# Will this change to a Trainium2 kernel pass its check?

The kernel runs 4 model parts in a row (eva02, gmlpl, whispd, pythia410) on the 8 cores of one Trainium2 chip. It is written with Tile and Bass and kept as a source tree under src/, which a build step joins into one file. The check builds it, runs it in the instruction-level simulator with the race detector on, and compares the outputs with a reference. The source before the change passes.

## The change

~~~diff
--- a/src/pythia410/cache.py
+++ b/src/pythia410/cache.py
@@ -21,9 +21,10 @@
             done.append(s.dve(nc.vector.tensor_copy(dst, ps)))
     s.keep(done, p.kt, *env.arena.homes(banks))
     return done
-def prepare(env, p):
+def clear(env, p):
+    env.nc.vector.memset(p.qd[:], 0.0)
+def tables(env, p):
     nc, n = env.nc, c.ROT
-    nc.gpsimd.memset(p.qd[:], 0.0)
     both = [c.B, 2, 2, n]
     nc.gpsimd.tensor_scalar(out=p.tab[:, :, 0:2, :], in0=p.cs[:].unsqueeze(2).to_broadcast(both), scalar1=0.125, scalar2=None, op0=Alu.mult)
     nc.gpsimd.tensor_copy(p.tab[:, :, 2:4, :], p.cs[:].unsqueeze(2).to_broadcast(both))
--- a/src/schedule.py
+++ b/src/schedule.py
@@ -88,6 +88,7 @@
         whisp.enter_rows(env, k, w, g.bout, 0)
         m.gather(w.y1[:], whisp.TO_ALL)
     whisp.source_turn(env, k, w)
+    wload.output_weights(env, w, stream, "o")
     with meet(env, "a", w.mg[:]) as m:
         whisp.self_attend(env, k, w)
         m.gather(w.mix[:], STATS)
@@ -96,7 +97,7 @@
     with meet(env, "b", eb.land[:]) as m:
         eva.down(env, k, e, "b", [0])
         whisp.source_values(env, k, w, range(3, 6))
-        wload.output_weights(env, w, stream)
+        wload.output_weights(env, w, stream, "co")
         eva.down(env, k, e, "b", [1, 2])
         m.scatter(eb.part[:], a=16)
     with meet(env, "a", w.pays[:], env.y1[0:2]) as m:
@@ -108,6 +109,7 @@
     with meet(env, "a", w.xn[:]) as m:
         whisp.join(env, k, w)
         m.gather(w.xn2[:], whisp.TO_ALL)
+    pcache.clear(env, q)
     with meet(env, "b", gb.rows[:], env.y0[2:5]) as m:
         eva.finish(env, k, e, "b", 1)
         gmlp.norm_rows(env, g, "b", eb.out)
@@ -133,7 +135,7 @@
         m.scatter(gb.part[:], a=16)
     pload.weights(env, q, stream)
     pload.values(env, q, stream)
-    pcache.prepare(env, q)
+    pcache.tables(env, q)
     pythia.turn_keys(env, k, q, CHUNKS[3:])
     with meet(env, "a", q.land[:, 0, :]) as m:
         pythia.tokens(env, k, q, w.y)
--- a/src/whispd/load.py
+++ b/src/whispd/load.py
@@ -16,8 +16,9 @@
         [(p.brow[i], p.brow[i][:], s("whispd_b_" + n).unsqueeze(0)) for i, n in enumerate(("o", "co", "down"))], after=after)
 def ffn_weights(env, p, stream, after=None):
     stream.load([(p.wup, p.wup[:], by_k(env, "up"))], [(p.wdown, p.wdown[:], by_k(env, "down"))], after=after)
-def output_weights(env, p, stream, after=None):
-    stream.load([(p.wo, p.wo[:], by_k(env, "o"))], [(p.wco, p.wco[:], by_k(env, "co"))], after=after)
+def output_weights(env, p, stream, name):
+    tile = {"o": p.wo, "co": p.wco}[name]
+    stream.load([(tile, tile[:], by_k(env, name))])
 def mask(env, p):
     nc = env.nc
     nc.gpsimd.memset(p.mask[:], 0.0)
~~~

## Review

The diff splits output_weights into an "o" load and a "co" load and moves the memset of p.qd from gpsimd to the vector engine at an earlier place. Which lines of src/ place, write or read wo, wco and qd, and which call output_weights or prepare?

~~~text
$ grep -rnE '\bwo\b|\bwco\b|\bqd\b|output_weights|pcache\.|prepare\(' src
src/schedule.py:99:        wload.output_weights(env, w, stream)
src/schedule.py:136:    pcache.prepare(env, q)
src/whispd/plan.py:31:        self.wo = t("w_wo", [128, c.KT, c.D])
src/whispd/plan.py:32:        self.wco = t("w_wco", [128, c.KT, c.D])
src/whispd/steps.py:45:        ticks = back(env, s, k, ps, c.T, p.mixt, p.wo, p.brow[0], [(k.ident[:c.T, :c.T], p.xb)], u)
src/whispd/steps.py:46:        s.keep(ticks[-1], p.mixt, p.wo, p.brow[0], p.xb, k.ones)
src/whispd/steps.py:63:        ticks = back(env, s, k, ps, c.OWN, p.cmixt, p.wco, p.brow[1], [(mine, p.hi), (mine, p.lo)], u)
src/whispd/steps.py:64:        s.keep(ticks[-1], p.cmixt, p.wco, p.brow[1], p.hi, p.lo, k.own[c.OWN], k.ones)
src/whispd/load.py:19:def output_weights(env, p, stream, after=None):
src/whispd/load.py:20:    stream.load([(p.wo, p.wo[:], by_k(env, "o"))], [(p.wco, p.wco[:], by_k(env, "co"))], after=after)
src/pythia410/output.py:31:    ticks = [s.pe(nc.tensor.matmul(ps[:, h, :], lhsT=p.mixt[:], rhs=p.wo[:, h * 512:(h + 1) * 512], start=False, stop=True)) for h in range(2)]
src/pythia410/output.py:36:    s.keep(ticks[1], p.hid, p.wdown, p.mixt, p.wo)
src/pythia410/plan.py:11:        self.qd = a["wave_a"].take("p_qd", [128, c.B, 2 * c.B])
src/pythia410/plan.py:16:        self.wo = t("p_wo", [128, c.D])
src/pythia410/attention.py:15:    flat, step = p.qd[:].rearrange("p b n -> p (b n)"), 2 * c.B + 1
src/pythia410/attention.py:31:        mm = nc.tensor.matmul(ps, lhsT=p.qd[:, b, :], rhs=p.kt[:, b, :], start=b == 0, stop=b == c.B - 1)
src/pythia410/attention.py:33:    s.keep(t, p.qd, p.kt)
src/pythia410/cache.py:24:def prepare(env, p):
src/pythia410/cache.py:26:    nc.gpsimd.memset(p.qd[:], 0.0)
src/pythia410/load.py:19:        [(p.wo, p.wo[:], s("pythia410_w_o"))],
src/eva02/plan.py:39:        self.wo = t("e_wo", [128, c.D])
src/eva02/attention.py:113:            mm = nc.tensor.matmul(ps[:, h, :], lhsT=w.mixt[:, i * 128:(i + 1) * 128], rhs=p.wo[:, h * 512:(h + 1) * 512], start=True, stop=True)
src/eva02/attention.py:120:        s.keep(t, w.mixt, p.wo)
src/eva02/load.py:13:    stream.load([(p.wo, p.wo[:], s("eva02_w_o"))], p.cols2.loads())
~~~

The grep showed wo and wco placed at src/whispd/plan.py lines 31 and 32, and qd taken from the region wave_a at src/pythia410/plan.py line 11. Which regions and neighbours does the whispd plan give wo and wco, and which of its tiles lie in wave_a?

~~~text
$ cat -n src/whispd/plan.py | sed -n '1,80p'
1	from src.common.arena import BF16, F32
2	from src.common.columns import Columns
3	from src.common.norm import NormBuffers
4	from src.whispd import config as c
5	class Plan:
6	    def __init__(self, env, k):
7	        a, s = env.arena, env.src
8	        t = a["side"].take
9	        self.wckv = t("w_wckv", [128, c.KT, 2, c.COLS])
10	        self.wqkv = t("w_wqkv", [128, c.KT, 3, c.COLS])
11	        self.wcq = t("w_wcq", [128, c.KT, c.COLS])
12	        self.wup = t("w_wup", [128, c.KT, c.FF])
13	        self.wdown = t("w_wdown", [128, c.FK, c.D])
14	        self.ckt = [t(f"w_ckt{g}", [n, c.SRC]) for g, (_, n) in enumerate(c.GROUPS)]
15	        self.cv = t("w_cv", [128, c.ST, c.COLS])
16	        self.bv = t("w_bv", [1, 2, c.COLS])
17	        self.brow = [t(f"w_brow{i}", [1, c.D]) for i in range(3)]
18	        self.mask = t("w_mask", [c.T, c.T])
19	        self.pay = t("w_pay", [c.T, c.PAY], F32)
20	        at = a["side"].at
21	        self.pd = t("w_pd", [c.T, c.D])
22	        self.y2own = t("w_y2own", [c.OWN, c.D])
23	        a["side"].rewind(at)
24	        self.hi = t("w_hi", [c.T, c.D])
25	        self.lo = t("w_lo", [c.T, c.D])
26	        at = a["side"].at
27	        self.mem = t("w_mem", [128, c.ST, c.D])
28	        self.memt = t("w_memt", [128, c.KT, c.SRC])
29	        end = a["side"].at
30	        a["side"].rewind(at)
31	        self.wo = t("w_wo", [128, c.KT, c.D])
32	        self.wco = t("w_wco", [128, c.KT, c.D])
33	        assert a["side"].at == end
34	        self.hid = t("w_hid", [128, c.FK, c.T])
35	        self.land = t("w_land", [c.T, 1, c.D])
36	        vec = [(n, s("whispd_" + n), 128) for n in ("g_a", "b_a", "g_c", "b_c", "g_m", "b_m", "b_up")]
37	        for n in ("b_q", "b_k", "b_cq", "b_ck"):
38	            vec += [(f"{n}{g}", env.ins["whispd_" + n][x:x + m], m) for g, (x, m) in enumerate(c.GROUPS)]
39	        self.cols = Columns(env, a["side"], "w", 6, vec)
40	        self.tokens(env, k)
41	    def tokens(self, env, k):
42	        zone = env.arena["main"]
43	        zone.rewind(env.main_free)
44	        t = zone.take
45	        at = zone.at
46	        self.mix = t("w_mix", [c.HALF, c.COLS])
47	        zone.rewind(at)
48	        self.pays = t("w_pays", [c.OWN, 8, c.PAY], F32)
49	        zone.rewind(at)
50	        self.x0 = t("w_x0", [c.OWN, c.D])
51	        self.y1 = t("w_y1", [c.OWN, c.D])
52	        self.xn2 = t("w_xn2", [c.OWN, c.D])
53	        at = zone.at
54	        self.y = t("w_y", [c.T, c.D])
55	        zone.rewind(at)
56	        self.xb = t("w_xb", [c.T, c.D])
57	        self.xn = t("w_xn", [c.T, c.D])
58	        self.ln = [NormBuffers(zone, f"w_ln{i}", n, c.D, k.power) for i, n in enumerate((c.T, c.T, c.OWN))]
59	        self.ht = t("w_ht", [128, c.KT, c.T])
60	        self.q = [t(f"w_q{g}", [n, c.T]) for g, (_, n) in enumerate(c.GROUPS)]
61	        self.kt = [t(f"w_kt{g}", [n, c.T]) for g, (_, n) in enumerate(c.GROUPS)]
62	        self.v = t("w_v", [c.T, c.COLS])
63	        self.neg = t("w_neg", [c.T, c.HEADS], F32)
64	        self.sum = t("w_sum", [c.T, c.HEADS], F32)
65	        self.p = t("w_p", [c.HALF, c.HEADS, c.T])
66	        self.pt = t("w_pt", [c.T, c.HEADS, c.HALF])
67	        self.mixt = t("w_mixt", [128, c.KT, c.T])
68	        self.cmixt = t("w_cmixt", [128, c.KT, c.OWN])
69	        self.oh = t("w_oh", [c.OWN, c.D])
70	        self.ol = t("w_ol", [c.OWN, c.D])
71	        self.fm = t("w_fm", [c.OWN, 4, 24], F32)
72	        zone = env.arena["wave_a"]
73	        t, start = zone.take, zone.at
74	        self.mg = t("w_mg", [c.HALF, 8, c.COLS])
75	        zone.rewind(start)
76	        self.cp = [t(f"w_cp{h}", [c.T, c.SRC]) for h in range(2)]
77	        zone.rewind(start)
78	        self.cmix = t("w_cmix", [c.OWN, 2, c.D])
79	        self.cpt = [t(f"w_cpt{h}", [128, c.ST, c.T]) for h in range(2)]
80	        zone.rewind(start)
~~~

What runs in schedule.py between the new and old places of the output_weights call, and around the new place of the qd clear?

~~~text
$ cat -n src/schedule.py | sed -n '38,117p'
38	    wload.source(env, w, stream)
39	    eva.project(env, k, e)
40	    eload.third(env, e, stream)
41	    with meet(env, "a", ea.land[:]) as m:
42	        eva.attend(env, pa)
43	        m.scatter(ea.part[:], a=16)
44	    k.select(env)
45	    with meet(env, "a", ea.rows[:]) as m:
46	        eva.attend(env, pb, 4)
47	        eva.own_rows(env, k, e, "a", pb)
48	        m.gather(ea.xn[:], SPREAD, a=16)
49	    with meet(env, "b", eb.land[:]) as m:
50	        eva.attend(env, pb)
51	        m.scatter(eb.part[:], a=16)
52	    eva.columns(env, k, e)
53	    with meet(env, "a", ea.st_all[:]) as m:
54	        eva.gate(env, k, e, "a")
55	        m.gather(ea.st_rows[:], STATS)
56	    gload.weights(env, g, stream, after=ea.ht)
57	    with meet(env, "b", eb.rows[:]) as m:
58	        eva.own_rows(env, k, e, "b", 2)
59	        m.gather(eb.xn[:], SPREAD, a=16)
60	    with meet(env, "a", ea.land[:]) as m:
61	        eva.down(env, k, e, "a", idle=4)
62	        m.scatter(ea.part[:], a=16)
63	    wload.attention_weights(env, w, stream, after=ea.mv)
64	    eva.gate(env, k, e, "b", [0])
65	    with meet(env, "a", ga.rows[:], env.y0[0:2]) as m:
66	        eva.finish(env, k, e, "a", 2)
67	        gmlp.norm_rows(env, g, "a", ea.out)
68	        m.gather(ga.xn[:], SPREAD, a=16)
69	        m.gather(ea.out[:], TO_DRAM, a=16)
70	    eva.gate(env, k, e, "b", [1])
71	    gmlp.ahead(env, k, g)
72	    with meet(env, "a", ga.st_all[:]) as m:
73	        gmlp.project_in(env, k, g, "a", main=False)
74	        m.gather(ga.st_rows[:], STATS)
75	    wload.ffn_weights(env, w, stream, after=ga.ht)
76	    wenter.residual_rows(env, w)
77	    eva.store(env, ea)
78	    gmlp.project_main(env, k, g, "a")
79	    with meet(env, "b", eb.st_all[:]) as m:
80	        eva.gate(env, k, e, "b", [2])
81	        m.gather(eb.st_rows[:], STATS)
82	    with meet(env, "a", w.land[:, 0, :], ga.land[:]) as m:
83	        gmlp.mix(env, k, g, "a")
84	        m.scatter(g.part3[:], whisp.TO_OWNERS, a=wc.OWN)
85	        gmlp.partials(env, k, g, "a")
86	        m.scatter(ga.part[:], a=16)
87	    with meet(env, "a", w.xb[:]) as m:
88	        whisp.enter_rows(env, k, w, g.bout, 0)
89	        m.gather(w.y1[:], whisp.TO_ALL)
90	    whisp.source_turn(env, k, w)
91	    with meet(env, "a", w.mg[:]) as m:
92	        whisp.self_attend(env, k, w)
93	        m.gather(w.mix[:], STATS)
94	    whisp.source_keys(env, k, w)
95	    whisp.source_values(env, k, w, range(3))
96	    with meet(env, "b", eb.land[:]) as m:
97	        eva.down(env, k, e, "b", [0])
98	        whisp.source_values(env, k, w, range(3, 6))
99	        wload.output_weights(env, w, stream)
100	        eva.down(env, k, e, "b", [1, 2])
101	        m.scatter(eb.part[:], a=16)
102	    with meet(env, "a", w.pays[:], env.y1[0:2]) as m:
103	        whisp.cross_attend(env, k, w)
104	        m.scatter(w.pay[:], "R (S a) n -> S a R n", a=wc.OWN)
105	        gmlp.finish(env, k, g, "a", ea.out, 1)
106	        m.gather(ga.out[:], TO_DRAM, a=16)
107	    gmlp.store(env, ga)
108	    with meet(env, "a", w.xn[:]) as m:
109	        whisp.join(env, k, w)
110	        m.gather(w.xn2[:], whisp.TO_ALL)
111	    with meet(env, "b", gb.rows[:], env.y0[2:5]) as m:
112	        eva.finish(env, k, e, "b", 1)
113	        gmlp.norm_rows(env, g, "b", eb.out)
114	        m.gather(gb.xn[:], SPREAD, a=16)
115	        m.gather(eb.out[:], TO_DRAM, a=16)
116	    pload.keys(env, q, stream, CHUNKS[:3], after=w.cmixt)
117	    with meet(env, "a", w.land[:, 0, :]) as m:
~~~

The plan answers the region question: src/whispd/plan.py line 30 rewinds side, so wo and wco (lines 31-32) reuse the bytes of mem and memt (lines 27-28), and mg, cp, cmix and cpt lie in wave_a (lines 72-79). Schedule line 90 runs source_turn just before the new "o" load. Hazards: H1 wo overwrites mem or memt before their last read; H2 the load's queue or slot order; H3 qd clears over live wave_a tiles; H4 the vector clear is unordered with a later writer or a reader of qd. Who reads and writes mem and memt, and when?

~~~text
$ cat -n src/whispd/steps.py | sed -n '1,70p'
1	from src.common.norm import row_norm
2	from src.common.own import sum_rows
3	from src.common.section import Section, wait
4	from src.common.warm import warm
5	from src.whispd import config as c
6	from src.whispd import cross_attention, enter, ffn, self_attention, source
7	from src.whispd.block import back, heads_t, norm_sum, turn
8	TO_OWNERS = "R (S a) n -> S (R a) n"
9	TO_ALL = "R a n -> S (R a) n"
10	def source_turn(env, k, p):
11	    pairs = env.arena.pairs
12	    with Section(env, "whisp_source_t") as s:
13	        t = p.cols.turn(env, k.ident, s)
14	        s.keep(t, pairs[3], p.cols.cols)
15	        done = source.turn_memory(env, s, p, k, (4, 5))
16	        s.keep(done[-2:], pairs[2])
17	        s.keep(done, p.memt)
18	def source_keys(env, k, p):
19	    with Section(env, "whisp_source_k") as s:
20	        s.keep(source.keys(env, s, p, (0, 1), None), p.cols.cols)
21	        s.keep(s.now("pe"), p.wckv, p.memt)
22	def source_values(env, k, p, tiles):
23	    with Section(env, "whisp_source_v") as s:
24	        source.values(env, s, p, k, (4, 5), tiles)
25	def enter_rows(env, k, p, bias, pair, idle=0):
26	    with Section(env, "whisp_enter") as s:
27	        warm(env, s, k, idle)
28	        enter.own_rows(env, s, p, k, bias, pair)
29	def self_attend(env, k, p, idle=0):
30	    with Section(env, "whisp_self") as s:
31	        warm(env, s, k, idle)
32	        warm(env, s, k, 14)
33	        t = row_norm(env, s, [p.ln[0]], [(p.xb[:], p.xn[:], None)], c.EPS)
34	        s.keep(t, p.xb)
35	        ready = turn(env, s, p, k, p.xn, p.ht, (4, 6), "g_a", "b_a", t)
36	        s.keep(ready, p.xn)
37	        got = self_attention.project(env, s, p, k, ready)
38	        self_attention.attend(env, s, p, k, *got)
39	def cross_attend(env, k, p, idle=0):
40	    a = env.arena
41	    with Section(env, "whisp_cross") as s:
42	        warm(env, s, k, idle)
43	        u = self_attention.turn_mix(env, s, p, k, 5)
44	        ps = a.pair(0, 384, c.T)
45	        ticks = back(env, s, k, ps, c.T, p.mixt, p.wo, p.brow[0], [(k.ident[:c.T, :c.T], p.xb)], u)
46	        s.keep(ticks[-1], p.mixt, p.wo, p.brow[0], p.xb, k.ones)
47	        warm(env, s, k, 14)
48	        t, low = norm_sum(env, s, p.ln[1], ps, ticks, p.hi, p.lo, p.xn)
49	        ready = turn(env, s, p, k, p.xn, p.ht, (4, 6), "g_c", "b_c", t)
50	        s.keep(ready, p.xn)
51	        qs = heads_t(env, s, p, p.q, p.wcq, p.ht, (2, 3), "b_cq", 0.125, ready=ready)
52	        s.keep(s.now("pe"), p.wcq, p.ht)
53	        cross_attention.attend(env, s, p, k, [qs, low])
54	def join(env, k, p, idle=0):
55	    a = env.arena
56	    with Section(env, "whisp_join") as s:
57	        warm(env, s, k, idle)
58	        warm(env, s, k, 12)
59	        t = cross_attention.join(env, s, p)
60	        u = cross_attention.turn_mix(env, s, p, k, 4, t)
61	        ps = a.pair(0, 384, c.OWN)
62	        mine = k.own[c.OWN][:]
63	        ticks = back(env, s, k, ps, c.OWN, p.cmixt, p.wco, p.brow[1], [(mine, p.hi), (mine, p.lo)], u)
64	        s.keep(ticks[-1], p.cmixt, p.wco, p.brow[1], p.hi, p.lo, k.own[c.OWN], k.ones)
65	        warm(env, s, k, 14)
66	        t, low = norm_sum(env, s, p.ln[2], ps, ticks, p.oh, p.ol, p.xn2)
67	        s.keep(t, p.xn2)
68	        s.keep(low, a.pairs[0])
69	def feed_forward(env, k, p, idle=0):
70	    with Section(env, "whisp_ffn") as s:
~~~

H1 rests on sizes and on whoever touches mem, and H3 on the tiles in wave_a and their span, from src/whispd/plan.py lines 27-33 and 72-80. What values do KT, ST, SRC, T and D have, which lines touch mem and memt, and where are wave_a, keep, homes and the stream's load defined?

~~~text
$ grep -rnE '\bmemt?\b|wave_a|def (keep|homes|load|take|rewind|tokens)\b|^(KT|ST|SRC|T|D|OWN|B|HALF|COLS|FK)\b.*=|^class ' src
src/gmlpl/config.py:2:D = 768
src/gmlpl/config.py:3:KT = D // 128
src/gmlpl/config.py:11:OWN = 32
src/gmlpl/plan.py:6:class Plan:
src/gmlpl/plan.py:28:        self.part3 = a["wave_a"].take("g_part3", [96, c.D])
src/gmlpl/plan.py:29:class Wave:
src/schedule.py:26:ZONES = (("const", 1792), ("front", 43520), ("main", 22528), ("wave_a", 33856), ("wave_b", 44288), ("side", 58496), ("link", 8192))
src/common/norm.py:10:class NormBuffers:
src/common/section.py:3:class Line:
src/common/section.py:26:class Section:
src/common/section.py:54:    def keep(self, ticks, *tensors):
src/common/arena.py:7:class Zone:
src/common/arena.py:10:    def take(self, name, shape, dtype=BF16):
src/common/arena.py:20:    def rewind(self, to=None):
src/common/arena.py:22:class Arena:
src/common/arena.py:38:    def homes(self, banks):
src/common/stream.py:2:class Stream:
src/common/stream.py:8:    def load(self, *groups, queue="sp", after=None):
src/common/constants.py:5:class Constants:
src/common/columns.py:3:class Columns:
src/common/columns.py:21:    def load(self, env):
src/common/env.py:7:class Env:
src/common/exchange.py:6:class Meeting:
src/whispd/config.py:3:D = 768
src/whispd/config.py:4:KT = D // 128
src/whispd/config.py:5:T = 96
src/whispd/config.py:6:HALF = 48
src/whispd/config.py:7:OWN = 12
src/whispd/config.py:10:COLS = HEADS * HD
src/whispd/config.py:12:SRC = 768
src/whispd/config.py:13:ST = SRC // 128
src/whispd/config.py:15:FK = FF // 128
src/whispd/source.py:11:            tr = nc.tensor.transpose(ps[:, i * 128:(i + 1) * 128], p.mem[:, i, kt * 128:(kt + 1) * 128], k.ident[:])
src/whispd/source.py:15:            done.append(s.act(nc.scalar.copy(p.memt[:, kt, :], ps)))
src/whispd/source.py:18:            done.append(s.dve(nc.vector.tensor_copy(p.memt[:, kt, :], ps)))
src/whispd/source.py:19:    s.keep(t, p.mem, k.ident)
src/whispd/source.py:29:                mm = nc.tensor.matmul(ps[:, h, :], lhsT=p.wckv[:, kt, 0, x:x + m], rhs=p.memt[:, kt, h * 384:(h + 1) * 384], start=kt == 0, stop=kt == c.KT - 1)
src/whispd/source.py:42:            mm = nc.tensor.matmul(ps, lhsT=p.memt[:, kt, i * 128:(i + 1) * 128], rhs=p.wckv[:, kt, 1, :], start=False, stop=kt == c.KT - 1)
src/whispd/source.py:46:    s.keep(t, p.memt, p.wckv, k.ones, p.bv)
src/whispd/plan.py:5:class Plan:
(72 lines in all)
~~~

H1: with KT, ST equal to 768 // 128 and D and SRC equal to 768, src/whispd/plan.py lines 27-32 give mem and wo the same shape and start, so wo covers mem and wco covers memt. src/whispd/source.py line 19 keeps mem after the turn; lines 29 and 42 read memt, and line 46 keeps it. This goes to the stream behind load: how does src/common/stream.py issue, order and count one group against two?

~~~text
$ cat -n src/common/stream.py | sed -n '1,50p'
1	RING = 12
2	class Stream:
3	    def __init__(self, env, ring=RING):
4	        self.env = env
5	        self.sems = [env.tc.alloc_semaphore(f"load_{i}") for i in range(ring)]
6	        self.next = 0
7	        self.queues = {"sp": env.nc.sync, "act": env.nc.scalar}
8	    def load(self, *groups, queue="sp", after=None):
9	        issue = self.queues[queue]
10	        done = {}
11	        with self.env.tc.tile_critical(name="load", done=done):
12	            if after is not None:
13	                issue.keepalive_nop([issue.lower_ap(after[:])])
14	            for group in groups:
15	                sem = self.sems[self.next % len(self.sems)]
16	                self.next += 1
17	                count = 0
18	                for _, out, src in group:
19	                    issue.dma_start(out=out, in_=src).then_inc(sem, 16)
20	                    count += 16
21	                done[(sem, count)] = list({id(t): t[:] for t, _, _ in group}.values())
22	                if after is not None:
23	                    done[(sem, count)].append(after[:])
24	                    after = None
~~~

H1 also rests on what keep does for mem, which the grep placed at src/common/section.py line 54. What does a Section's keep attach to a tensor, and how does a later access outside the section become ordered after it?

~~~text
$ cat -n src/common/section.py | sed -n '1,80p'
1	from collections import namedtuple
2	Tick = namedtuple("Tick", "line n")
3	class Line:
4	    def __init__(self, tc, name, step=1):
5	        self.sem, self.step, self.n = tc.alloc_semaphore(name), step, 0
6	    def mark(self, inst):
7	        inst.then_inc(self.sem, self.step)
8	        self.n += self.step
9	        return Tick(self, self.n)
10	    @property
11	    def now(self):
12	        return Tick(self, self.n)
13	def flat(ticks):
14	    for t in ticks:
15	        if isinstance(t, (list, tuple)) and not isinstance(t, Tick):
16	            yield from flat(t)
17	        elif t is not None:
18	            yield t
19	def wait(engine, *ticks):
20	    top = {}
21	    for t in flat(ticks):
22	        if t.n > top.get(t.line, 0):
23	            top[t.line] = t.n
24	    for line, n in top.items():
25	        engine.wait_ge(line.sem, n)
26	class Section:
27	    def __init__(self, env, name):
28	        self.env, self.name, self.done = env, name, {}
29	        self.lines, self.kept = env.lines, {}
30	    def __enter__(self):
31	        for line in self.lines.values():
32	            line.n = 0
33	        self.guard = self.env.tc.tile_critical(name=self.name, done=self.done)
34	        self.guard.__enter__()
35	        return self
36	    def __exit__(self, *error):
37	        if error[0] is None:
38	            for (_, line), (tensor, n) in self.kept.items():
39	                self.done.setdefault((line.sem, n), []).append(tensor[:])
40	            for line in self.lines.values():
41	                if line.n:
42	                    self.done.setdefault((line.sem, line.n), [])
43	        return self.guard.__exit__(*error)
44	    def pe(self, inst):
45	        return self.lines["pe"].mark(inst)
46	    def act(self, inst):
47	        return self.lines["act"].mark(inst)
48	    def dve(self, inst):
49	        return self.lines["dve"].mark(inst)
50	    def pool(self, inst):
51	        return self.lines["pool"].mark(inst)
52	    def now(self, name):
53	        return self.lines[name].now
54	    def keep(self, ticks, *tensors):
55	        for tick in flat([ticks]):
56	            for tensor in tensors:
57	                key = tensor.name, tick.line
58	                if tick.n > self.kept.get(key, (None, 0))[1]:
59	                    self.kept[key] = tensor, tick.n
~~~

H3: the capped grep left out the later files, so the wave_a list is incomplete; src/whispd/plan.py lines 72-80, src/gmlpl/plan.py line 28 and src/pythia410/plan.py line 11 are known. Which lines of src/ take from wave_a or rewind, and which build a plan?

~~~text
$ grep -rnE 'wave_a|wave_\{|"wave|\.rewind\(|Plan\(|Wave\(|\.tokens\(' src
src/gmlpl/plan.py:26:            a["wave_" + w].rewind()
src/gmlpl/plan.py:27:        self.w = {w: Wave(env, a["wave_" + w], k, w) for w in c.WAVES}
src/gmlpl/plan.py:28:        self.part3 = a["wave_a"].take("g_part3", [96, c.D])
src/schedule.py:26:ZONES = (("const", 1792), ("front", 43520), ("main", 22528), ("wave_a", 33856), ("wave_b", 44288), ("side", 58496), ("link", 8192))
src/schedule.py:139:        pythia.tokens(env, k, q, w.y)
src/schedule.py:158:        e, g, w = EvaPlan(env, k), GmlpPlan(env, k), WhispPlan(env, k)
src/schedule.py:159:        q = PythiaPlan(env, k)
src/whispd/plan.py:23:        a["side"].rewind(at)
src/whispd/plan.py:30:        a["side"].rewind(at)
src/whispd/plan.py:40:        self.tokens(env, k)
src/whispd/plan.py:43:        zone.rewind(env.main_free)
src/whispd/plan.py:47:        zone.rewind(at)
src/whispd/plan.py:49:        zone.rewind(at)
src/whispd/plan.py:55:        zone.rewind(at)
src/whispd/plan.py:72:        zone = env.arena["wave_a"]
src/whispd/plan.py:75:        zone.rewind(start)
src/whispd/plan.py:77:        zone.rewind(start)
src/whispd/plan.py:80:        zone.rewind(start)
src/pythia410/plan.py:8:        t = a["wave_b"].take
src/pythia410/plan.py:11:        self.qd = a["wave_a"].take("p_qd", [128, c.B, 2 * c.B])
src/pythia410/plan.py:12:        a["front"].rewind()
src/pythia410/plan.py:28:        a["wave_a"].rewind()
src/pythia410/plan.py:29:        t = a["wave_a"].take
src/eva02/plan.py:17:        a["front"].rewind()
src/eva02/plan.py:40:        self.w = {w: Wave(env, a["wave_" + w], k, w) for w in c.WAVES}
~~~

H3: src/whispd/plan.py lines 72-80 rewind wave_a to one start, so mg, cp and cmix start at the same place there and cpt follows cmix, and src/pythia410/plan.py line 11 takes qd from the zone. H4: src/common/section.py lines 37-42 list the kept tensors under their counts, and the final count of each line that advanced, also where no tensor is kept at it. H2: src/common/stream.py line 16 advances one semaphore per group. Schedule lines 108-109 run join before the new clear. Which wave_a tiles do cross attend, join and turn_mix read or write, and which do they keep?

~~~text
$ cat -n src/whispd/cross_attention.py | sed -n '1,80p'
1	from concourse.mybir import AluOpType as Alu
2	from concourse.mybir import ActivationFunctionType as Act
3	from src.common.arena import BF16
4	from src.common.env import AX
5	from src.common.section import wait
6	from src.whispd import config as c
7	def attend(env, s, p, k, queries):
8	    nc, a = env.nc, env.arena
9	    stats = p.pay[:, c.COLS // 2:]
10	    out = a.bank(6, c.COLS, c.T).rearrange("p (h e) -> p h e", h=c.HEADS)
11	    scored, expd, turned, copied = [], [], [], []
12	    def scores(h):
13	        g, r = c.head_rows(h)
14	        ps = a.pair(h % 2, 384, c.T)
15	        wait(nc.tensor, queries, expd[h - 2] if h > 1 else None)
16	        for i in range(2):
17	            mm = nc.tensor.matmul(ps[:, i, :], lhsT=p.q[g][r:r + 64, :], rhs=p.ckt[g][r:r + 64, i * 384:(i + 1) * 384], start=True, stop=True)
18	        scored.append(s.pe(mm))
19	        wait(nc.vector, scored[h])
20	        top = s.dve(nc.vector.tensor_reduce(out=stats[:, h:h + 1], in_=ps, axis=AX.XY, op=Alu.max, negate=True))
21	        wait(nc.scalar, top, turned[h - 2] if h > 1 else None)
22	        expd.append(s.act(nc.scalar.activation(out=p.cp[h % 2][:].rearrange("p (i n) -> p i n", i=2), in_=ps, func=Act.Exp, bias=stats[:, h:h + 1], accum_out=stats[:, 3 + h:4 + h])))
23	    def turn(h):
24	        pt = a.bank16(4 + h % 2, c.ST * c.T).rearrange("p (s t) -> p s t", s=c.ST)
25	        wait(nc.tensor, expd[h], copied[h - 2] if h > 1 else None)
26	        for i in range(c.ST):
27	            tr = nc.tensor.transpose(pt[:, i, :], p.cp[h % 2][:, i * 128:(i + 1) * 128], k.ident[:c.T, :c.T])
28	        turned.append(s.pe(tr))
29	        wait(nc.vector, turned[h], valued[h - 2] if h > 1 else None)
30	        copied.append(s.dve(nc.vector.tensor_copy(p.cpt[h % 2][:], pt)))
31	    valued = []
32	    def values(h):
33	        wait(nc.tensor, copied[h])
34	        for i in range(c.ST):
35	            mm = nc.tensor.matmul(out[:, h, :], lhsT=p.cpt[h % 2][:, i, :], rhs=p.cv[:, i, h * 64:(h + 1) * 64], start=i == 0, stop=i == c.ST - 1)
36	        valued.append(s.pe(mm))
37	    scores(0), scores(1), turn(0), scores(2), values(0), turn(1), values(1), turn(2), values(2)
38	    wait(nc.vector, expd)
39	    r = s.dve(nc.vector.reciprocal(p.sum[:], stats[:, 3:6]))
40	    wait(nc.vector, r, valued[-1])
41	    done = s.dve(nc.vector.tensor_tensor(out=p.pay[:, :c.COLS // 2].bitcast(BF16).rearrange("p (h e) -> p h e", h=c.HEADS), in0=out, in1=p.sum[:].unsqueeze(2).to_broadcast([c.T, c.HEADS, 64]), op=Alu.mult))
42	    s.keep(valued[-1], *p.q, *p.ckt, p.cv, *p.cp, *p.cpt, k.ident)
43	    s.keep(done, p.pay, p.sum, *a.pairs)
44	    return done
45	def join(env, s, p):
46	    nc = env.nc
47	    stats = p.pays[:, :, c.COLS // 2:].rearrange("p (i j) s -> p i j s", i=2)
48	    neg, tot = stats[:, :, :, 0:3], stats[:, :, :, 3:6]
49	    view = lambda i, n: p.fm[:, i, :n * 12].rearrange("p (i j s) -> p i j s", i=n, j=4)
50	    low, w, den = view(0, 1), view(1, 2), view(2, 1)
51	    both = [c.OWN, 2, 4, 3]
52	    def dve(inst):
53	        t = s.dve(inst)
54	        wait(nc.vector, t)
55	        return t
56	    dve(nc.vector.tensor_tensor(out=low, in0=neg[:, 0:1], in1=neg[:, 1:2], op=Alu.min))
57	    t = dve(nc.vector.tensor_tensor(out=w, in0=low.to_broadcast(both), in1=neg, op=Alu.subtract))
58	    wait(nc.scalar, t)
59	    wait(nc.vector, s.act(nc.scalar.activation(out=p.fm[:, 1, :], in_=p.fm[:, 1, :], func=Act.Exp)))
60	    dve(nc.vector.tensor_tensor(out=w, in0=w, in1=tot, op=Alu.mult))
61	    dve(nc.vector.tensor_tensor(out=den, in0=w[:, 0:1], in1=w[:, 1:2], op=Alu.add))
62	    dve(nc.vector.reciprocal(p.fm[:, 3, :12], p.fm[:, 2, :12]))
63	    dve(nc.vector.tensor_tensor(out=w, in0=w, in1=view(3, 1).to_broadcast(both), op=Alu.mult))
64	    for i in range(2):
65	        share = p.fm[:, 1, i * 12:(i + 1) * 12].rearrange("p (j h) -> p j h", j=4).unsqueeze(3).to_broadcast([c.OWN, 4, 3, 64])
66	        heads = p.pays[:, 4 * i:4 * i + 4, :c.COLS // 2].bitcast(BF16).rearrange("p j (h e) -> p j h e", h=3)
67	        t = s.dve(nc.vector.tensor_tensor(out=p.cmix[:, i, :].rearrange("p (j h e) -> p j h e", j=4, h=3), in0=heads, in1=share, op=Alu.mult))
68	    wait(nc.vector, t)
69	    done = s.dve(nc.vector.tensor_tensor(out=p.cmix[:, 0, :], in0=p.cmix[:, 0, :], in1=p.cmix[:, 1, :], op=Alu.add))
70	    s.keep(done, p.pays, p.fm)
71	    return done
72	def turn_mix(env, s, p, k, bank, ready, free=None):
73	    nc = env.nc
74	    ps = env.arena.bank16(bank, c.KT * c.OWN).rearrange("p (k t) -> p k t", k=c.KT)
75	    wait(nc.tensor, ready, free)
76	    for kt in range(c.KT):
77	        tr = nc.tensor.transpose(ps[:, kt, :], p.cmix[:, 0, kt * 128:(kt + 1) * 128], k.ident[:c.OWN, :c.OWN])
78	    t = s.pe(tr)
79	    wait(nc.vector, t)
80	    u = s.dve(nc.vector.tensor_copy(p.cmixt[:], ps))
~~~

The read of src/common/stream.py and src/common/section.py left open what tile_critical guards when it is entered and left, which decides whether the "o" load waits for mem, whether ring semaphores may be reused, and whether the vector memset waits. Where do the libraries or the docs define tile_critical and its done map?

~~~text
$ grep -rnE tile_critical docs
(library or docs, not printed)
~~~

The last lines answered in part: src/whispd/cross_attention.py line 42 keeps cp and cpt, lines 67-69 write cmix on the vector engine, line 77 reads it on the tensor engine, and line 70 does not keep cmix; the print stops at line 80. The docs hits point to docs/trainium-docs/programming-models/02-tile.md lines 118-140. Which lines of src/ use or keep cmix, mg, cp, cpt and part3, and how large is B?

~~~text
$ grep -rnE '\bcmix\b|\bmg\b|\bcpt?\b|\bpart3\b|^B\b|\bqd\b|\(flat|flat\[' src
src/gmlpl/plan.py:28:        self.part3 = a["wave_a"].take("g_part3", [96, c.D])
src/gmlpl/steps.py:44:            t = output.partial(env, s, p, w, slice(1, 192, 2), 96, 0, p.part3, mixed)
src/gmlpl/steps.py:45:            s.keep(t, p.part3)
src/schedule.py:84:        m.scatter(g.part3[:], whisp.TO_OWNERS, a=wc.OWN)
src/schedule.py:91:    with meet(env, "a", w.mg[:]) as m:
src/whispd/self_attention.py:62:    rows = p.mg[:].rearrange("p (h j) f -> p h (j f)", h=2)
src/whispd/self_attention.py:70:    s.keep(t, p.mg, k.ident)
src/whispd/plan.py:74:        self.mg = t("w_mg", [c.HALF, 8, c.COLS])
src/whispd/plan.py:76:        self.cp = [t(f"w_cp{h}", [c.T, c.SRC]) for h in range(2)]
src/whispd/plan.py:78:        self.cmix = t("w_cmix", [c.OWN, 2, c.D])
src/whispd/plan.py:79:        self.cpt = [t(f"w_cpt{h}", [128, c.ST, c.T]) for h in range(2)]
src/whispd/cross_attention.py:22:        expd.append(s.act(nc.scalar.activation(out=p.cp[h % 2][:].rearrange("p (i n) -> p i n", i=2), in_=ps, func=Act.Exp, bias=stats[:, h:h + 1], accum_out=stats[:, 3 + h:4 + h])))
src/whispd/cross_attention.py:27:            tr = nc.tensor.transpose(pt[:, i, :], p.cp[h % 2][:, i * 128:(i + 1) * 128], k.ident[:c.T, :c.T])
src/whispd/cross_attention.py:30:        copied.append(s.dve(nc.vector.tensor_copy(p.cpt[h % 2][:], pt)))
src/whispd/cross_attention.py:35:            mm = nc.tensor.matmul(out[:, h, :], lhsT=p.cpt[h % 2][:, i, :], rhs=p.cv[:, i, h * 64:(h + 1) * 64], start=i == 0, stop=i == c.ST - 1)
src/whispd/cross_attention.py:42:    s.keep(valued[-1], *p.q, *p.ckt, p.cv, *p.cp, *p.cpt, k.ident)
src/whispd/cross_attention.py:67:        t = s.dve(nc.vector.tensor_tensor(out=p.cmix[:, i, :].rearrange("p (j h e) -> p j h e", j=4, h=3), in0=heads, in1=share, op=Alu.mult))
src/whispd/cross_attention.py:69:    done = s.dve(nc.vector.tensor_tensor(out=p.cmix[:, 0, :], in0=p.cmix[:, 0, :], in1=p.cmix[:, 1, :], op=Alu.add))
src/whispd/cross_attention.py:77:        tr = nc.tensor.transpose(ps[:, kt, :], p.cmix[:, 0, kt * 128:(kt + 1) * 128], k.ident[:c.OWN, :c.OWN])
src/whispd/cross_attention.py:81:    s.keep(t, p.cmix, k.ident)
src/pythia410/config.py:4:B = 48
src/pythia410/plan.py:11:        self.qd = a["wave_a"].take("p_qd", [128, c.B, 2 * c.B])
src/pythia410/attention.py:15:    flat, step = p.qd[:].rearrange("p b n -> p (b n)"), 2 * c.B + 1
src/pythia410/attention.py:19:        s.dve(nc.vector.tensor_copy(flat[rows, h * c.B:h * c.B + (c.B - 1) * step + 1:step], ps[rows, 0, :]))
src/pythia410/attention.py:31:        mm = nc.tensor.matmul(ps, lhsT=p.qd[:, b, :], rhs=p.kt[:, b, :], start=b == 0, stop=b == c.B - 1)
src/pythia410/attention.py:33:    s.keep(t, p.qd, p.kt)
src/pythia410/cache.py:26:    nc.gpsimd.memset(p.qd[:], 0.0)
~~~

Still open is what a section with a done map waits for when it starts, and how an instruction outside it is ordered after it. Does a section's entry wait for earlier accesses to its tiles, does a tile missing from done still count as used by it, and may a done semaphore be used again?

~~~text
$ cat -n docs/trainium-docs/programming-models/02-tile.md | sed -n '116,176p'
(library or docs, not printed)
~~~

The last print did not show src/pythia410/plan.py, so which tiles follow its wave_a rewind at lines 28-29 stays open. H1, H2 and the conflicts of qd with the whispd tiles were traced on printed lines, with the placement in src/common/arena.py unread. Does the check on the changed kernel bear out that every moved access is still ordered?

## Verdict

1. The change issues the wo load after source_turn (schedule line 90) instead of after source_values. wco stays at its place. The qd memset moves from gpsimd to vector, after join (lines 108-110).
2. H1: whispd plan lines 27-33 rewind side. With KT = ST = 6 and D = SRC = 768, wo covers exactly mem, and wco covers memt. source.py line 11 reads mem in the turn and line 19 keeps it; the later readers at lines 29 and 42 read memt. The early wo load therefore touches no memt byte. By Tile's docs (02-tile.md 153-154) the load waits for earlier work on wo, and at a section's edges accesses to aliases, that is tensors put over common bytes by alloc_sbuf_tensor_at with differing names, are ordered as if they overlapped in one tensor; the kernel has to list true values (line 168). That arena.py places tiles this way is likely, not read.
3. H2: stream.py lines 14-21 give each group the next semaphore, and no load stands between the two calls, so the ring order is unchanged. Docs line 157 holds back an increment of a listed semaphore until the section before has reached its count (increments from other cores excepted, line 174). A cycle is unlikely.
4. H3: qd follows g_part3 and likely starts where mg, cp and cmix start. self_attention.py line 70 and cross_attention.py lines 42 and 81 keep mg, cp, cpt and cmix, so the memset waits. Open: eva02 and gmlpl tiles of wave a, and the tiles after the rewind at pythia410/plan.py line 28.
5. H4: the memset lies outside a section, and attention.py line 19 writes qd later, so Tile should order them.
6. The weightiest risk is a live tile under qd; no printed line shows one. The kernel likely passes.

Forecast: passes.

## The check

~~~text
tile_stack_eva02_gmlpl_whispd_pythia410.py: 48 modules, 2308 lines
Relative error of output 0 in the simulator: 5.332e-03
Relative error of output 1 in the simulator: 6.440e-03
Relative error of output 2 in the simulator: 7.941e-03
Relative error of output 3 in the simulator: 8.376e-03
1 passed
~~~

## What the pass rests on

The check passed, with four relative errors from 5.332e-03 to 8.376e-03, which bears out the ordering but not its reason. The wo load now follows source_turn directly, on the bytes of mem, so the tick under which mem is kept at src/whispd/source.py line 19 weighs most. Which tick is t there, and which earlier ticks does the turn make?

~~~text
$ cat -n src/whispd/source.py | sed -n '1,47p'
1	from concourse.mybir import AluOpType as Alu
2	from src.common.section import wait
3	from src.whispd import config as c
4	def turn_memory(env, s, p, k, banks, free=None):
5	    nc = env.nc
6	    done = []
7	    for kt in range(c.KT):
8	        ps = env.arena.bank16(banks[kt % len(banks)], c.SRC)
9	        wait(nc.tensor, free if kt < len(banks) else done[kt - len(banks)])
10	        for i in range(c.ST):
11	            tr = nc.tensor.transpose(ps[:, i * 128:(i + 1) * 128], p.mem[:, i, kt * 128:(kt + 1) * 128], k.ident[:])
12	        t = s.pe(tr)
13	        if kt % 2:
14	            wait(nc.scalar, t)
15	            done.append(s.act(nc.scalar.copy(p.memt[:, kt, :], ps)))
16	        else:
17	            wait(nc.vector, t)
18	            done.append(s.dve(nc.vector.tensor_copy(p.memt[:, kt, :], ps)))
19	    s.keep(t, p.mem, k.ident)
20	    return done
21	def keys(env, s, p, pairs, ready, free=None):
22	    nc = env.nc
23	    out = []
24	    wait(nc.tensor, ready, free)
25	    for g, (x, m) in enumerate(c.GROUPS):
26	        ps = env.arena.pair(pairs[g], 384, m)
27	        for h in range(2):
28	            for kt in range(c.KT):
29	                mm = nc.tensor.matmul(ps[:, h, :], lhsT=p.wckv[:, kt, 0, x:x + m], rhs=p.memt[:, kt, h * 384:(h + 1) * 384], start=kt == 0, stop=kt == c.KT - 1)
30	        wait(nc.vector, s.pe(mm))
31	        out.append(s.dve(nc.vector.tensor_scalar(out=p.ckt[g][:].rearrange("p (h n) -> p h n", h=2), in0=ps, scalar1=p.cols(f"b_ck{g}"), scalar2=None, op0=Alu.add)))
32	        s.keep(out[-1], p.ckt[g], env.arena.pairs[pairs[g]])
33	    return out
34	def values(env, s, p, k, banks, tiles):
35	    nc = env.nc
36	    out = []
37	    for n, i in enumerate(tiles):
38	        ps = env.arena.bank(banks[n % 2], c.COLS)
39	        wait(nc.tensor, out[n - 2] if n > 1 else None)
40	        nc.tensor.matmul(ps, lhsT=k.ones[:], rhs=p.bv[:, 1, :], start=True, stop=False)
41	        for kt in range(c.KT):
42	            mm = nc.tensor.matmul(ps, lhsT=p.memt[:, kt, i * 128:(i + 1) * 128], rhs=p.wckv[:, kt, 1, :], start=False, stop=kt == c.KT - 1)
43	        t = s.pe(mm)
44	        wait(nc.scalar, t)
45	        out.append(s.act(nc.scalar.copy(p.cv[:, i, :], ps)))
46	    s.keep(t, p.memt, p.wckv, k.ones, p.bv)
47	    s.keep(out[-1], p.cv, *env.arena.homes(banks))
~~~

The overlap of wo with mem counts as an alias only if the placement uses distinct names, which stayed unread in src/common/arena.py; the zone's take is its line 10. Does take place each tensor by hand under its own name, and does the zone advance as the computed sizes assume?

~~~text
$ cat -n src/common/arena.py | sed -n '1,45p'
1	from concourse import mybir
2	BF16, F32, U8 = mybir.dt.bfloat16, mybir.dt.float32, mybir.dt.uint8
3	WIDTH = {BF16: 2, F32: 4, U8: 1}
4	BASE = 16512
5	TOP = 229312
6	HOME = (0, 0, 1, 1, 2, 2, 3, 4)
7	class Zone:
8	    def __init__(self, nc, name, start, end):
9	        self.nc, self.name, self.start, self.end, self.at, self.high = nc, name, start, end, start, start
10	    def take(self, name, shape, dtype=BF16):
11	        size = WIDTH[dtype]
12	        for n in shape[1:]:
13	            size *= n
14	        size = (size + 31) // 32 * 32
15	        assert self.at + size <= self.end, f"zone {self.name}: {name} needs {size} bytes, {self.end - self.at} left"
16	        tensor = self.nc.alloc_sbuf_tensor_at(name, list(shape), dtype, offset=self.at)
17	        self.at += size
18	        self.high = max(self.high, self.at)
19	        return tensor
20	    def rewind(self, to=None):
21	        self.at = self.start if to is None else to
22	class Arena:
23	    def __init__(self, nc, zones):
24	        self.nc = nc
25	        assert nc.sbuf_base <= BASE
26	        self.slab = nc.alloc_sbuf_tensor("arena", [128, TOP - nc.sbuf_base], U8)
27	        at, self.zones = BASE, {}
28	        for name, size in zones:
29	            self.zones[name] = Zone(nc, name, at, at + size)
30	            at += size
31	        assert at <= TOP, f"zones reach {at - TOP} bytes past the end"
32	        self.pairs = [nc.alloc_psum_tensor(f"banks{i}", [128, 1 + (i < 3), 512], F32) for i in range(5)]
33	    def __getitem__(self, name):
34	        return self.zones[name]
35	    def span(self, name, first, last):
36	        self.zones[name] = Zone(self.nc, name, self.zones[first].start, self.zones[last].end)
37	        return self.zones[name]
38	    def homes(self, banks):
39	        return [self.pairs[i] for i in sorted({HOME[b] for b in banks})]
40	    def bank(self, i, n=512, rows=128):
41	        return self.pairs[HOME[i]][:rows, i % 2 if i < 6 else 0, :n]
42	    def bank16(self, i, n=1024, rows=128):
43	        return self.pairs[HOME[i]][:].bitcast(BF16)[:rows, i % 2 if i < 6 else 0, :n]
44	    def pair(self, i, n=512, rows=128):
45	        return self.pairs[i][:rows, :, :n]
~~~

src/common/arena.py line 16 places each tensor by hand under its own name and line 17 advances by its size, so wo and mem are aliases as assumed. src/whispd/source.py line 12 marks the tensor engine once per kt, and line 19 keeps mem at the last mark. Does the check fail when mem is kept at count 1, while the other keeps stay as they are?

The keep at src/whispd/source.py line 19 names the last tensor-engine tick of the turn as the point where mem is finished. The wo load, at schedule line 99 in the old source, now follows that section directly and writes the same bytes as mem. With mem listed at count 1, the load is likely ordered after that count of the turn and no later one, so its DMA can overwrite mem while transposes of line 11 still read it. The kernel should fail with a data race between the DMA's write of w_wo and a transpose's read of w_mem.

~~~diff
--- a/src/whispd/source.py
+++ b/src/whispd/source.py
@@ -16,7 +16,8 @@
         else:
             wait(nc.vector, t)
             done.append(s.dve(nc.vector.tensor_copy(p.memt[:, kt, :], ps)))
-    s.keep(t, p.mem, k.ident)
+    s.keep(t._replace(n=1), p.mem)
+    s.keep(t, k.ident)
     return done
 def keys(env, s, p, pairs, ready, free=None):
     nc = env.nc
~~~

The build should succeed and the simulator should stop with a RaceCondition between the DMA write of w_wo and a tensor-engine transpose that reads w_mem in source_turn.

~~~text
tile_stack_eva02_gmlpl_whispd_pythia410.py: 48 modules, 2309 lines
E   concourse.bass_interp.WorkerRaceCondition: Worker process crashed during simulation: 2 (exit code 1), 3 (exit code 1), 4 (exit code 1), 5 (exit code 1), 7 (exit code 1), 8 (exit code 1)
E   Worker 2 raised bass_rust.RaceCondition: Single-core race (core 1)
E   WRITE(timed_kernel/w_wo_272) without proper synchronization with prior op READ(timed_kernel/w_mem_270) which is PE instruction #690, but this WRITE is only synchronized with PE instructions through #689. The current op is SDMA packets on HWDGE queue of SP (qSPDynamicHW) engines 0,1,2,3,4,5,6,7,8,9,10,11,12,13,14,15 (#67 on engine 0).
E   Prior Instruction I-2069 :  PE Matmult wait:S[load_1]>=32 out=[dt.bfloat16@banks2_set:[[2048, 128], [1, 128]]] in=[dt.bfloat16@timed_kernel/ident_96_set:[[128, 128], [1, 128]], dt.bfloat16@timed_kernel/w_mem_270_set:[[4608, 128], [1, 128]]] start_tensor_calc=True stop_tensor_calc=True is_transpose=True tile_size=(128, 128) tile_position=(0, 0)  layer=timed_kernel
E   Current Instruction I-2128 :  SP DMACopy wait:S[line_pe]>=171 out=[dt.bfloat16@timed_kernel/w_wo_272_set:[[4608, 128], [768, 6], [1, 768]]] in=[dt.bfloat16@whispd_w_o_set:[[768, 128], [98304, 6], [1, 768]]] queue=qSPDynamicHW mode=Copy oob_is_err=True cce_op=AluOpType.bypass single_packet=False ant_dge_precooked=True  update:S[load_5]+=16 layer=timed_kernel
E   Prior READ AP: PhysicalAccessPattern(ap=[[4608, 128], [1, 128]], offset=0, dtype=dt.bfloat16, dynamic_ap_info=None, memref='timed_kernel/w_mem_270', memsetref='timed_kernel/w_mem_270_set', shape_register=None, bass_ap=None)
E   Current WRITE AP: PhysicalAccessPattern(ap=[[4608, 128], [768, 6], [1, 768]], offset=0, dtype=dt.bfloat16, dynamic_ap_info=None, memref='timed_kernel/w_wo_272', memsetref='timed_kernel/w_wo_272_set', shape_register=None, bass_ap=None)
E   Shadow view of prior READ:1033
E   Shadow view of current WRITE:209
E   Prior Instruction Traceback:
E     File "test_sim_stack_eva02_gmlpl_whispd_pythia410.py", line 1161, in test_tile_stack_eva02_gmlpl_whispd_pythia410
E       _rtest()
E     File "test_sim_stack_eva02_gmlpl_whispd_pythia410.py", line 867, in test_tile_stack_eva02_gmlpl_whispd_pythia410
E       _ret = tile_stack_eva02_gmlpl_whispd_pythia410_kernel(tc, ins, outs)
E     File "src/main.py:9, in tile_stack_eva02_gmlpl_whispd_pythia410_kernel
E       schedule__run(tc, ins, outs)
E     File "src/schedule.py:162, in schedule__run
E       schedule__program(env, k, stream, e, g, w, q)
E     File "src/schedule.py:90, in schedule__program
E       whispd_steps__source_turn(env, k, w)
E     File "src/whispd/steps.py:15, in whispd_steps__source_turn
E       done = whispd_source__turn_memory(env, s, p, k, (4, 5))
E     File "src/whispd/source.py:11, in whispd_source__turn_memory
E       tr = nc.tensor.transpose(ps[:, i * 128:(i + 1) * 128], p.mem[:, i, kt * 128:(kt + 1) * 128], k.ident[:])
E   Current Instruction Traceback:
E     File "test_sim_stack_eva02_gmlpl_whispd_pythia410.py", line 1161, in test_tile_stack_eva02_gmlpl_whispd_pythia410
E       _rtest()
E     File "test_sim_stack_eva02_gmlpl_whispd_pythia410.py", line 867, in test_tile_stack_eva02_gmlpl_whispd_pythia410
E       _ret = tile_stack_eva02_gmlpl_whispd_pythia410_kernel(tc, ins, outs)
E     File "src/main.py:9, in tile_stack_eva02_gmlpl_whispd_pythia410_kernel
E       schedule__run(tc, ins, outs)
E     File "src/schedule.py:162, in schedule__run
E       schedule__program(env, k, stream, e, g, w, q)
E     File "src/schedule.py:91, in schedule__program
E       whispd_load__output_weights(env, w, stream, "o")
E     File "src/whispd/load.py:21, in whispd_load__output_weights
E       stream.load([(tile, tile[:], whispd_load__by_k(env, name))])
E     File "src/common/stream.py:19, in load
E       issue.dma_start(out=out, in_=src).then_inc(sem, 16)
E   caused by RuntimeError: in instruction I-2128: OpDebugInfo(OpDebugInfoData { op_name: None, tensorizer_id: None, filename: Some("tile_stack_eva02_gmlpl_whispd_pythia410.py"), lineno: Some(287), bass_funcname: Some("common_stream__Stream.load"), kernel_name: Some("test_tile_stack_eva02_gmlpl_whispd_pythia410:timed_kernel"), 
E   (The other workers' errors are in this exception's `raised`, and on stderr.)
1 failed
~~~

## Why

The wo load now follows source_turn directly, and src/whispd/plan.py places wo on the bytes of mem. src/whispd/source.py line 19 keeps mem at the turn's last tensor-engine tick, which marks the last transpose that reads it; so kept, the changed kernel passed. With mem kept at count 1 instead, worker 2 raised a RaceCondition: the DMA write of w_wo waited for line_pe at 171 and was ordered through PE instruction 689, but not behind 690, a transpose that reads w_mem. The runs do not isolate the qd memset's move to the vector engine. In these runs, the wo load onto mem's bytes held where mem was kept at the turn's last tensor-engine tick, and in the changed kernel it raced where mem was kept at count 1.

Read before the verdict: src/whispd/plan.py:1-80, src/schedule.py:38-117, src/whispd/steps.py:1-70, src/common/stream.py:1-50, src/common/section.py:1-80, src/whispd/cross_attention.py:1-80, docs/trainium-docs/programming-models/02-tile.md:116-176.
